# Will this change to a Trainium2 kernel pass its check?

The kernel runs 3 model parts in a row (internvit, dcn, santa) on the 8 cores of one Trainium2 chip. It is written with Tile and Bass and kept as a source tree under src/, which a build step joins into one file. The check builds it, runs it in the instruction-level simulator with the race detector on, and compares the outputs with a reference. The source before the change passes.

## The change

~~~diff
--- a/src/common/exchange.py
+++ b/src/common/exchange.py
@@ -3,36 +3,45 @@
 from concourse import mybir
 from concourse.replica_groups import get_cc_xor_peer_info, get_hbm_peer
 from src.common.types import CORES, GROUPS
+class Group:
+    def __init__(self, sem):
+        self.sem, self.broadcasts, self.single, self.sources = sem, 0, Counter(), []
 class Line:
     def __init__(self, tc, cc):
-        self.tc, self.cc, self.used, self.sent, self.sources = tc, cc, 0, None, []
-        self.broadcasts, self.single = 0, Counter()
+        self.tc, self.cc, self.used = tc, cc, 0
+        self.keep_count()
     def _sem(self):
         self.used += 1
         return self.cc.sems[self.used - 1]
     def keep_count(self):
-        self.sent = self._sem()
+        before, self.sent = getattr(self, "sent", None), Group(self._sem())
+        return before
+    def settle(self, group=None):
+        g = group or self.sent
+        if g.single:
+            for arm in self.tc.SwitchCoreId([mybir.EngineType.Pool], n=128):
+                self.cc.wait_inc(g.sem, g.broadcasts + g.single[arm.logical], acquire_for_writing=g.sources, block_collective=True)
+        else:
+            self.cc.wait_inc(g.sem, g.broadcasts, acquire_for_writing=g.sources, block_collective=True)
+        g.broadcasts, g.single, g.sources = 0, Counter(), []
     def _broadcast(self, out, mine, **pattern):
-        sem = self._sem()
-        if self.sent:
-            self.broadcasts += self.tc.nc.gpsimd.remote_dma_broadcast_local_sem_inc
-            self.sources.append(mine)
-        return sem, self.cc.remote_dma_broadcast_einops(out, mine, remote_sem=sem, local_sem=self.sent, **pattern)
+        sem, g = self._sem(), self.sent
+        g.broadcasts += self.tc.nc.gpsimd.remote_dma_broadcast_local_sem_inc
+        g.sources.append(mine)
+        return sem, self.cc.remote_dma_broadcast_einops(out, mine, remote_sem=sem, local_sem=g.sem, **pattern)
     def _single(self, arm, to, out, mine, sem):
-        if self.sent:
-            self.single[arm] += bin(to["dma_engine_mask"]).count("1")
-        self.cc.remote_dma(out, mine, remote_sem=sem, local_sem=self.sent, **to)
-    def gather(self, out, mine, pattern, **wait):
+        g = self.sent
+        g.single[arm] += bin(to["dma_engine_mask"]).count("1")
+        self.cc.remote_dma(out, mine, remote_sem=sem, local_sem=g.sem, **to)
+    def gather(self, out, mine, pattern):
         sem, inc = self._broadcast(out[:], mine[:], repeat=pattern)
-        self.cc.wait_inc(sem, inc, acquire=[out[:]], **wait)
-    def meet(self, flags, flag):
-        self.gather(flags, flag, "R p c -> S p R c", block_collective=True)
+        self.cc.wait_inc(sem, inc, acquire=[out[:]])
     def swap(self, out, mine, pattern):
         sem, inc = self._broadcast(out[:], mine[:], rearrange=pattern)
         self.cc.wait_inc(sem, inc, acquire=[out[:]])
     def to_sibling(self, out, mine):
         sem = self._sem()
-        self.sources += [mine] if self.sent else []
+        self.sent.sources.append(mine)
         for arm in self.tc.SwitchCoreId([mybir.EngineType.Pool], n=128):
             peer = get_hbm_peer(arm.pa)
             to = dict(pid=peer.peer_pid, routing_id=peer.peer_routing_id, dma_engine_mask=peer.peer_dma_mask)
@@ -40,7 +49,7 @@
         self.cc.wait_inc(sem, 16, acquire=[out])
     def to_first(self, *items):
         sem = self._sem()
-        self.sources += [mine for _, mine, _ in items] if self.sent else []
+        self.sent.sources += [mine for _, mine, _ in items]
         route = lambda core, rank, node: get_cc_xor_peer_info(core, rank, node_id_4=node)
         total = sum(bin(route(r, r, 0).peer_dma_mask).count("1") for r in range(1, CORES))
         for arm in self.tc.SwitchCoreId([mybir.EngineType.Pool], n=128):
@@ -52,9 +61,6 @@
                     self._single(arm.logical, to, slot(rank), mine, sem)
             else:
                 self.cc.wait_inc(sem, total * len(items), acquire=[every[:] for _, _, every in items])
-    def finish(self):
-        for arm in self.tc.SwitchCoreId([mybir.EngineType.Pool], n=128):
-            self.cc.wait_inc(self.sent, self.broadcasts + self.single[arm.logical], acquire_for_writing=self.sources, block_collective=True)
 class Exchange:
     def __init__(self, k):
         self.k = k
--- a/src/dcn/cross1.py
+++ b/src/dcn/cross1.py
@@ -63,7 +63,7 @@
         for step in (a.turn, a.statistics, a.keep):
             step()
         out, _ = share(k, f, d.parts[1], pp[1:3])
-        done = down(k, f, m, pp[3], None, range(11, 13))
+        done = down(k, f, m, pp[3], None, range(11, 14))
         out, shared = share(k, f, d.parts[2], pp[1:3], *out)
         f.finish(done, m.hid, pp[3], k.stream.slot("down2"), k.stream.slot("down3"))
         for o in out[2:]:
@@ -76,11 +76,12 @@
     b = Second(k, d, d.parts[1], pp[0][:, 0, :], pp[0][:, 1, :], pp[3][:, 0, :])
     c = Second(k, d, d.parts[2], pp[1][:, 0, :], pp[1][:, 1, :], pp[3][:, 1, :])
     with k.flows.section("dcn_others") as f:
-        k.stream.issue(f, "sd3", share_b(k, f, m, pp[3]))
+        share_b(k, f, m, pp[3])
         turned = turn_own(k, f, m.y0A, m.y0rA, s.every0["A"], pp[1][:, 1, :])
         b.within(f).product()
         b.total()
         b.hidden()
+        k.stream.issue(f, "sd3", b.summed)
         c.within(f).product()
         for mark in (b.z, b.summed):
             f.finish(mark, pp[0])
--- a/src/dcn/finish.py
+++ b/src/dcn/finish.py
@@ -36,7 +36,7 @@
         bank = [pp[0][:, i, 0:P].bitcast(BF16).rearrange("p (m q) -> p m q", m=2) for i in range(2)]
         ready = normalize(k, f, d, p)
         made = [deep(k, f, d, p, b, pp[1][:, b, :], ready) for b in range(2)]
-        done = down(k, f, m, pp[3], None, range(13, 16))
+        done = down(k, f, m, pp[3], None, range(14, 16))
         f.finish(done, m.hid, pp[3], k.stream.slot("down3"))
         for b, (m, z) in enumerate(made):
             f.pe.wait(m)
--- a/src/dcn/plan.py
+++ b/src/dcn/plan.py
@@ -8,13 +8,11 @@
     **parts("x1", lambda n, b: [2, 8 * n], F32, 57344, 63488, 62464),
     **parts("x1h", lambda n, b: [2, 8 * n], BF16, 65536, 66304, 67072),
     **parts("h1", lambda n, b: [2, 8 * n], BF16, 67584, 68352, 44544),
-    "flag": ([1], F32, 69120),
     "gn": ([256], BF16, 69632),
     "bn": ([256], BF16, 70144),
     "bd3": ([256], BF16, 70656),
     "pk2": ([128], BF16, 72192),
     "cols2": ([47], F32, 72448),
-    "flags": ([8, 1], F32, 76256),
     **parts("stall", lambda n, b: [8, b, 6], F32, 76512, 76896, 73152),
     "st3": ([2, 6], F32, 77280),
     **parts("st", lambda n, b: [b, 6], F32, 77376, 77440, 77344),
@@ -22,11 +20,13 @@
     **parts("rs", lambda n, b: [b], F32, 77568, 77600, 77792),
     "bc0": ([2], F32, 77728),
     **parts("h2all", lambda n, b: [8, 8 * n], BF16, 79872, 82944, 86016),
+    "d2gotA": ([8, 192], BF16, 82944),
 }
+OVER_WO = parts("x1all", lambda n, b: [8, 2, 8 * n], BF16, 0, 6144, 12288)
 OVER_UP = {
-    **parts("x1all", lambda n, b: [8, 2, 8 * n], BF16, 0, 6144, 12288),
-    **parts("d2got", lambda n, b: [8, 8 * n], BF16, 16384, 19456, 22528),
-    **parts("d2p", lambda n, b: [8, 8 * n], BF16, 24576, 27648, 30720),
+    "d2gotB": ([8, 192], BF16, 0),
+    "d2gotC": ([8, 128], BF16, 3072),
+    **parts("d2p", lambda n, b: [8, 8 * n], BF16, 5120, 8192, 11264),
 }
 OVER_C0 = {
     **parts("x2", lambda n, b: [2, 8 * n], F32, 0, 1536, 3072),
@@ -37,6 +37,6 @@
     **parts("y1", lambda n, b: [b, 256], BF16, 40960, 41984, 43008),
     **parts("h2", lambda n, b: [8 * n], BF16, 43520, 43904, 44288),
     "xpC": ([1, 256], F32, 63488),
-    "y1T": ([2, 192], BF16, 49152),
+    "y1T": ([2, 192], BF16, 71168),
 }
 
--- a/src/internvit/attend.py
+++ b/src/internvit/attend.py
@@ -81,7 +81,7 @@
         for to, part in pieces:
             ins = nc.vector.tensor_mul(to, part(mix), part(rc))
         self.mixfree[s % 2] = f.dve.tick(ins)
-    def stage(self, f, s, ahead, before=None, between=None):
+    def stage(self, f, s, ahead, before=None, between=None, late=0):
         if before is not None:
             self.invert(f, s - 1, 0)
         for kb in range(cfg.KB):
@@ -91,7 +91,7 @@
                 self.invert(f, s - 1, 1)
             if ahead and kb in UNITS_AT:
                 self.max_unit(f, s + 1, UNITS_AT.index(kb))
-            if before is not None and kb == 0:
+            if before is not None and kb == late:
                 self.divide(f, s - 1, before)
             for work in (between or {}).get(kb, ()):
                 work()
--- a/src/internvit/half_b.py
+++ b/src/internvit/half_b.py
@@ -21,14 +21,15 @@
         banks = [pair[:, 0, 0:256].rearrange("p (k q) -> p k q", k=4) for pair in (pp[0], pp[3])]
         f.dve.wait(xb)
         half = lambda i: [lambda: a.project(banks[i], range(4 * i, 4 * i + 4)), lambda: a.residual(range(4 * i, 4 * i + 4))]
-        att.stage(f, 3, False, v.mixb, {2: half(0), 4: half(1), 7: [a.mean]})
-        a.center()
+        att.stage(f, 3, False, v.mixb, {0: half(0), 2: half(1), 5: [a.mean, a.center], 7: [a.variance]}, 1)
         att.invert(f, 3, 0)
-        a.variance(lambda: att.invert(f, 3, 1))
+        att.invert(f, 3, 1)
+        a.finish()
         att.divide(f, 3, v.mixb)
-        k.stream.issue(f, "su3", f.pe.tick(warm(k, pp[3][:, 0, :], 96)))
-        a.finish()
         a.carry()
+        k.stream.issue(f, "su3", att.mixfree[1])
+        warm(k, pp[3][:, 0, :], 48)
+        f.pe.tick(warm(k, pp[3][:, 0, :], 1))
         f.finish(att.mixfree[1], v.mixb, v.rc, pp[1])
         f.finish(att.exps[att.blocks - 1], pp[2])
         f.finish(a.projected, k.stream.slot("wo0"), k.stream.slot("wo1"))
--- a/src/internvit/mlp.py
+++ b/src/internvit/mlp.py
@@ -48,9 +48,6 @@
         f.finish(done, m.hid, pp[3], k.stream.slot("down0"), k.stream.slot("down1"))
         f.finish(up.done[3], m.hB, *(k.stream.slot(f"up{j}") for j in range(4)))
         f.finish(up.out[3], m.hid, k.late.cols, pp[0], pp[1])
-def used_up(k, flag):
-    with k.flows.section("vit_used_up") as f:
-        f.finish(f.pool.tick(k.nc.gpsimd.memset(flag[:], 1.0)), flag)
 def share_a(k, f, m, pair, done, carried):
     nc = k.nc
     out = pair[:].rearrange("p b (m q) -> p (b m) q", m=4)
@@ -78,7 +75,6 @@
         act.append(f.act.tick(ins))
     f.finish(dve[1], m.cB, pair, k.late.cols)
     f.finish(act[1], m.sB, pair, k.late.cols)
-    return dve[0]
 def total_a(k, m):
     with k.flows.section("vit_total_A") as f:
         for p, q in PARTS.items():
--- a/src/internvit/plan.py
+++ b/src/internvit/plan.py
@@ -55,9 +55,9 @@
     "y0AB": ([8, 24], BF16, 59776),
     "y0AC": ([8, 16], BF16, 60160),
     "y0A": ([8, 64], BF16, 60416),
-    "y0rA": ([512], BF16, 59392),
+    "y0rA": ([512], BF16, 61440),
     "y0B": ([8, 64], BF16, 60416),
-    "y0rB": ([512], BF16, 61440),
+    "y0rB": ([512], BF16, 59392),
     "hB": ([2, 8, 64], BF16, 67584),
     "ob": ([8], F32, 77664),
     "db": ([8], F32, 77696),
--- a/src/santa/plan.py
+++ b/src/santa/plan.py
@@ -9,22 +9,23 @@
     "bd": ([256], BF16, 72640),
 }
 OVER_Y = {"every0A": ([8, 512], BF16, 0)}
-OVER_UP = {
+OVER_X1 = {
     "yall": ([8, 2, 192], BF16, 0),
     "every1B": ([8, 2, 256], BF16, 6144),
-    "st3all": ([8, 2, 6], F32, 16384),
-    "mv": ([2, 2], F32, 16768),
-    "rs": ([2], F32, 16800),
-    "every1C": ([8, 1, 256], BF16, 16896),
-    "tt": ([4, 192], F32, 24576),
-    "hid": ([8, 192], BF16, 27648),
-    "res": ([2, 192], BF16, 30720),
+}
+OVER_UP = {
+    "every1C": ([8, 1, 256], BF16, 0),
+    "hid": ([8, 192], BF16, 8192),
+    "res": ([2, 192], BF16, 13760),
+    "st3all": ([8, 2, 6], F32, 13312),
+    "mv": ([2, 2], F32, 13696),
+    "rs": ([2], F32, 13728),
 }
 OVER_SLOTS = {
     6: {"got0": ([8, 192], BF16, 0), "got1": ([8, 192], BF16, 3072)},
     7: {"every0B": ([8, 512], BF16, 0)},
     8: {"h": ([16, 192], BF16, 0)},
     11: {"every1A": ([8, 2, 256], BF16, 0)},
-    12: {f"every2{h}{i}": ([8, 128], BF16, 2048 * (2 * "ab".index(h) + i)) for h in "ab" for i in range(2)},
+    12: {"tt": ([4, 192], F32, 0)} | {f"every2{h}{i}": ([8, 128], BF16, 2048 * (2 * "ab".index(h) + i)) for h in "ab" for i in range(2)},
 }
 
--- a/src/schedule.py
+++ b/src/schedule.py
@@ -17,24 +17,24 @@
     ln1.padding(k, v)
     with k.x.line(SEMS, [t[:] for t in tiles]) as line:
         internvit(k, line, v, m, d, s, att)
-        tokens(k, line, m, d, s, dcn(k, line, m, d, s))
+        tokens(k, line, m, d, s, *dcn(k, line, m, d, s))
 def internvit(k, line, v, m, d, s, att):
     ln1.statistics(k, v, lambda f, *ready: qkv.prepare(k, f, v, *ready))
     line.gather(v.srall[0 : ln1.ROWS], v.sr[0 : ln1.ROWS], "R p c -> S p R c")
     enter.run(k, v, att)
     enter.to_owners(line, v.mixa, v.gotA)
+    line.settle()
     half_b.run(k, v, m, att)
+    line.to_sibling(m.hA[:, 1], m.hA[:, 0])
     enter.to_owners(line, v.mixb, v.gotB)
-    line.to_sibling(m.hA[:, 1], m.hA[:, 0])
     vmlp.first(k, v, m, lambda f: weights.fold(k, f), lambda f: small_loads(k, f, d, s))
     line.to_sibling(m.hB[:, 1], m.hB[:, 0])
+    line.settle()
     line.to_sibling(m.gA[:], m.sA[:])
     vmlp.second_up(k, m)
     vmlp.total_a(k, m)
     for p in d.parts:
         line.gather(p.yT, getattr(m, "y0A" + p.name), "R p j q -> S p R j q")
-    vmlp.used_up(k, d.flag)
-    line.meet(d.flags, d.flag)
 def dcn(k, line, m, d, s):
     a, b, c = d.parts
     x1 = lambda p: line.gather(p.x1all, p.x1h, "R p m c -> S p R m c")
@@ -48,12 +48,12 @@
     finish.run_a(k, d, m, s)
     line.gather(s.st3all[0 : a.rows], d.st3[0 : a.rows], "R p b c -> S p R b c")
     line.gather(s.yall, d.y1T, "R p m t -> S p R m t")
+    tokens_sent = line.keep_count()
     d2(c)
-    line.keep_count()
     others = cross1.others(k, d, m, s)
     line.to_sibling(m.gB[:], m.sB[:])
     h2(b)
-    return others
+    return others, tokens_sent
 def small_loads(k, f, d, s):
     b_down = k.ins[santa.N + "b_down"]
     weights.load_columns(k, f, d)
@@ -65,10 +65,11 @@
 def own_rows(s, m, half):
     every = s.every0[half]
     return lambda r: every[:, r], getattr(m, "y0r" + half)[:], every
-def tokens(k, line, m, d, s, others):
+def tokens(k, line, m, d, s, others, sent):
     a, b, c = d.parts
     smlp.run_up(k, s, *others)
     line.gather(c.h2all, c.h2, "R p c -> S p R c")
+    line.settle(sent)
     for p in (b, c):
         line.gather(p.stall[0 : p.rows], p.st[0 : p.rows], "R p b c -> S p R b c")
     line.to_first(rows(s, a), own_rows(s, m, "A"))
@@ -90,5 +91,5 @@
         y2 = ((s.every2a[i], P, s.y2a[i]), (s.every2b[i], 64, s.y2b[i]))
         line.to_first(*((lambda r, e=every, n=n: e[0:n, r], y[0:n], every) for every, n, y in y2))
         store(k, s, f"2.{i}")
-    line.finish()
+    line.settle()
 
--- a/src/setup.py
+++ b/src/setup.py
@@ -8,7 +8,7 @@
 from src.internvit import plan as vplan
 from src.santa import config as santa
 from src.santa import plan as splan
-SLOTS = [*range(19), 0, 1, 9]
+SLOTS = [*range(19), 2, 3, 9]
 def setup(k):
     sem, ins = k.tc.alloc_semaphore, k.ins
     some = lambda name, n: [sem(f"{name}{i}") for i in range(n)]
@@ -17,8 +17,8 @@
     k.stream.plan(vit.loads(ins) + dcn.loads(ins) + santa.loads(ins), SLOTS)
     place, over = k.arena.place, k.arena.over_slots
     v, m, d, s = place("vit", vplan.ENTER), place("mlp", vplan.MLP), place("dcn", dplan.PLACES), place("santa", splan.PLACES)
-    more = [(d, place("dcn2", dplan.LATER)), (d, over("dcn3", dplan.OVER_UP, 2, 4)), (d, over("dcn4", dplan.OVER_C0, 10))]
-    more += [(s, place("santa2", splan.OVER_Y)), (s, over("santa3", splan.OVER_UP, 2, 4))]
+    more = [(d, place("dcn2", dplan.LATER)), (d, over("dcn3", dplan.OVER_UP, 4, 2)), (d, over("dcn4", dplan.OVER_C0, 10)), (d, over("dcn5", dplan.OVER_WO, 0, 2))]
+    more += [(s, place("santa2", splan.OVER_Y)), (s, over("santa3", splan.OVER_UP, 4, 2)), (s, over("santa4", splan.OVER_X1, 0, 2))]
     more += [(s, over(f"santa_{n}", places, n)) for n, places in splan.OVER_SLOTS.items()]
     for layer, tensors in more:
         vars(layer).update(vars(tensors))
@@ -32,5 +32,5 @@
     return v, m, d, s
 def arrivals(v, m, d, s):
     parts = [getattr(p, n) for n in ("yT", "x1all", "d2got", "stall", "h2all") for p in d.parts]
-    return [v.srall, v.gotA, v.gotB, *(getattr(m, n + h) for n in "hg" for h in "AB"), d.flags, *parts, s.st3all, s.yall, *s.every0.values(), *s.every1.values(), s.got0, s.got1, *s.every2a, *s.every2b]
+    return [v.srall, v.gotA, v.gotB, *(getattr(m, n + h) for n in "hg" for h in "AB"), *parts, s.st3all, s.yall, *s.every0.values(), *s.every1.values(), s.got0, s.got1, *s.every2a, *s.every2b]
 
~~~

## Review

The change adds settles to src/schedule.py and moves a send and keep_count there. In which order do the sections, gathers and sends of the kernel run before the change?

~~~text
$ cat -n src/schedule.py | sed -n '1,80p'
1	import concourse.bass as bass
2	from src.common.types import P
3	from src.dcn import cross0, cross1, finish, weights
4	from src.internvit import enter, half_b, ln1, qkv
5	from src.internvit import mlp as vmlp
6	from src.internvit.attend import Attend
7	from src.outputs import store
8	from src.santa import config as santa
9	from src.santa import mlp as smlp
10	from src.santa.down import reduce
11	from src.setup import arrivals, setup
12	SEMS = 34
13	def run(k):
14	    v, m, d, s = setup(k)
15	    pp, tiles = k.arena.pp, arrivals(v, m, d, s)
16	    att = Attend(k, v, (pp[0], pp[3]), [pp[2][:, i, :] for i in range(2)], [pp[1][:, i, :] for i in range(2)])
17	    ln1.padding(k, v)
18	    with k.x.line(SEMS, [t[:] for t in tiles]) as line:
19	        internvit(k, line, v, m, d, s, att)
20	        tokens(k, line, m, d, s, dcn(k, line, m, d, s))
21	def internvit(k, line, v, m, d, s, att):
22	    ln1.statistics(k, v, lambda f, *ready: qkv.prepare(k, f, v, *ready))
23	    line.gather(v.srall[0 : ln1.ROWS], v.sr[0 : ln1.ROWS], "R p c -> S p R c")
24	    enter.run(k, v, att)
25	    enter.to_owners(line, v.mixa, v.gotA)
26	    half_b.run(k, v, m, att)
27	    enter.to_owners(line, v.mixb, v.gotB)
28	    line.to_sibling(m.hA[:, 1], m.hA[:, 0])
29	    vmlp.first(k, v, m, lambda f: weights.fold(k, f), lambda f: small_loads(k, f, d, s))
30	    line.to_sibling(m.hB[:, 1], m.hB[:, 0])
31	    line.to_sibling(m.gA[:], m.sA[:])
32	    vmlp.second_up(k, m)
33	    vmlp.total_a(k, m)
34	    for p in d.parts:
35	        line.gather(p.yT, getattr(m, "y0A" + p.name), "R p j q -> S p R j q")
36	    vmlp.used_up(k, d.flag)
37	    line.meet(d.flags, d.flag)
38	def dcn(k, line, m, d, s):
39	    a, b, c = d.parts
40	    x1 = lambda p: line.gather(p.x1all, p.x1h, "R p m c -> S p R m c")
41	    d2 = lambda p: line.swap(p.d2got, p.d2p, "R p s c -> s p R c")
42	    st = lambda p: line.gather(p.stall[0 : p.rows], p.st[0 : p.rows], "R p b c -> S p R b c")
43	    h2 = lambda p: line.gather(p.h2all, p.h2, "R p c -> S p R c")
44	    cross0.run(k, d)
45	    x1(a), d2(a), x1(b)
46	    cross1.run_a(k, d, m)
47	    h2(a), st(a), x1(c), d2(b)
48	    finish.run_a(k, d, m, s)
49	    line.gather(s.st3all[0 : a.rows], d.st3[0 : a.rows], "R p b c -> S p R b c")
50	    line.gather(s.yall, d.y1T, "R p m t -> S p R m t")
51	    d2(c)
52	    line.keep_count()
53	    others = cross1.others(k, d, m, s)
54	    line.to_sibling(m.gB[:], m.sB[:])
55	    h2(b)
56	    return others
57	def small_loads(k, f, d, s):
58	    b_down = k.ins[santa.N + "b_down"]
59	    weights.load_columns(k, f, d)
60	    own = [(s.bd[:, P * i : P * i + P], b_down[bass.ds(k.spid * P + 1024 * i, P)]) for i in range(2)]
61	    f.finish(weights.load_rows(k, f, d, *own), s.bd)
62	def rows(s, p):
63	    every = s.every1[p.name]
64	    return lambda r: every[0 : p.rows, r], p.y1[0 : p.rows], every
65	def own_rows(s, m, half):
66	    every = s.every0[half]
67	    return lambda r: every[:, r], getattr(m, "y0r" + half)[:], every
68	def tokens(k, line, m, d, s, others):
69	    a, b, c = d.parts
70	    smlp.run_up(k, s, *others)
71	    line.gather(c.h2all, c.h2, "R p c -> S p R c")
72	    for p in (b, c):
73	        line.gather(p.stall[0 : p.rows], p.st[0 : p.rows], "R p b c -> S p R b c")
74	    line.to_first(rows(s, a), own_rows(s, m, "A"))
75	    vmlp.total_b(k, m)
76	    smlp.own_rows(k, s, m)
77	    line.to_first(own_rows(s, m, "B"))
78	    for what in ("1A", "0A", "0B"):
79	        store(k, s, what)
80	    smlp.run_down(k, s)
~~~

Lines 36 and 37 of src/schedule.py show a flag gather after the three yT gathers, which the change drops; line 52 shows keep_count called once. The change splits the final send count into groups, and src/schedule.py did not show how wait_inc works. In which file and lines of lib/concourse are wait_inc and block_collective defined?

~~~text
$ grep -rnE 'def wait_inc|block_collective|acquire_for_writing|def remote_dma|remote_dma_broadcast_local_sem_inc' lib/concourse
(library or docs, not printed)
~~~

The search pointed to lib/concourse/tile.py lines 607 to 806 for the collective rules and wait_inc. What must be settled before a source is written again, according to lines 590 to 668?

~~~text
$ cat -n lib/concourse/tile.py | sed -n '590,668p'
(library or docs, not printed)
~~~

The change edits SLOTS in src/setup.py, but the key order of the loads has not been shown. What is the order of keys in the internvit load list?

~~~text
$ cat -n src/internvit/config.py | sed -n '1,17p'
1	N = "internvit_"
2	D, HID = 1024, 2048
3	KB = D // 128
4	POS = 1024
5	HALVES = 2
6	HALF = POS // HALVES
7	HEADS, HEAD = 2, 64
8	OWN = 64
9	EPS = 1e-6
10	SCALE = HEAD**-0.5
11	LATE = [N + n for n in ("ls_a", "b_o", "g_m", "b_m", "b_up", "b_down", "ls_m")]
12	def loads(ins):
13	    rows = lambda n: ins[N + n].rearrange("(k p) c -> p k c", p=128)
14	    out = [(f"wo{j}", [(rows("w_o")[:, 4 * j : 4 * j + 4, :], (4, D))]) for j in range(2)]
15	    out += [(f"up{j}", [(rows("w_up")[:, 4 * (j % 2) : 4 * (j % 2) + 4, D * (j // 2) : D * (j // 2) + D], (4, D))]) for j in range(4)]
16	    out += [(f"down{j}", [(rows("w_down")[:, 4 * j : 4 * j + 4, :], (4, D))]) for j in range(4)]
17	    return out
~~~

The change removes the flag gather and moves down group 13 from src/dcn/finish.py to src/dcn/cross1.py. Which engines in src/internvit/mlp.py write sA and sB?

~~~text
$ cat -n src/internvit/mlp.py | sed -n '1,80p'
1	from src.dcn.parts import COLUMNS as PARTS
2	from src.internvit import config as cfg
3	from src.internvit.feed import Up, down
4	from src.internvit.norm2 import Half
5	from src.common.types import ACT, ALU, GELU, LOG_EXP, wide
6	def first(k, v, m, fold, beside):
7	    nc, pp = k.nc, k.arena.pp
8	    k.pid = nc.vector.partition_id()
9	    with k.flows.section("vit_mlp_a") as f:
10	        nc.scalar.preload_act_table_set(GELU)
11	        b = Half(k, f, v, m, "B", pp[3][:, 1, 0:128], f.dve)
12	        up = Up(k, f, m, "A")
13	        for g in range(4):
14	            up.part(g)
15	            up.gelu(g)
16	            if g == 1:
17	                o = b.project(pp[3][:, 0, :].rearrange("p (k q) -> p k q", k=8))
18	                f.finish(o, v.gotB, k.stream.slot("wo0"), k.stream.slot("wo1"))
19	                b.residual()
20	                f.sp.wait(o, b.x2m)
21	                beside(f)
22	            if g == 2:
23	                b.mean()
24	                b.center()
25	        nc.scalar.preload_act_table_set(LOG_EXP)
26	        b.variance()
27	        b.finish()
28	        b.carry()
29	        fold(f)
30	        nc.scalar.preload_act_table_set(GELU)
31	        f.finish(up.done[3], m.hA, *(k.stream.slot(f"up{j}") for j in range(4)))
32	        f.finish(b.rsm, pp[3], k.c.eps6)
33	        f.finish(b.sqm, m.xhB)
34	        f.finish(b.varied, m.xhB, m.sqB, m.rsB, k.c.ones)
35	        f.finish(b.carried, m.rsB, m.cB, m.x2B, v.xb, m.db)
36	        f.finish(up.out[3], pp[0], pp[1])
37	        done = down(k, f, m, pp[2], up.out)
38	        share_a(k, f, m, pp[2], done, b.carried)
39	        f.finish(done, m.hid, *(k.stream.slot(f"down{j}") for j in range(4)))
40	def second_up(k, m):
41	    pp = k.arena.pp
42	    with k.flows.section("vit_up_b") as f:
43	        up = Up(k, f, m, "B")
44	        for g in range(4):
45	            up.part(g)
46	            up.gelu(g)
47	        done = down(k, f, m, pp[3], up.out, range(8))
48	        f.finish(done, m.hid, pp[3], k.stream.slot("down0"), k.stream.slot("down1"))
49	        f.finish(up.done[3], m.hB, *(k.stream.slot(f"up{j}") for j in range(4)))
50	        f.finish(up.out[3], m.hid, k.late.cols, pp[0], pp[1])
51	def used_up(k, flag):
52	    with k.flows.section("vit_used_up") as f:
53	        f.finish(f.pool.tick(k.nc.gpsimd.memset(flag[:], 1.0)), flag)
54	def share_a(k, f, m, pair, done, carried):
55	    nc = k.nc
56	    out = pair[:].rearrange("p b (m q) -> p (b m) q", m=4)
57	    ls = wide(k.late.block(cfg.N + "ls_m", cfg.KB), cfg.OWN)
58	    c, x2, s = m.cA, m.x2A, m.sA
59	    f.dve.wait(done, carried)
60	    sent = f.dve.tick(nc.vector.tensor_mul(s[:], out[:, :, 64:128], ls))
61	    f.finish(sent, s)
62	    t = f.dve.tick(nc.vector.tensor_mul(c[:], out[:, :, 0:64], ls))
63	    f.dve.wait(t)
64	    o = f.dve.tick(nc.vector.tensor_add(c[:], c[:], x2[:]))
65	    f.finish(o, c, x2, pair, k.late.cols)
66	    return sent
67	def share_b(k, f, m, pair):
68	    nc, dve, act = k.nc, [], []
69	    for bank in (0, 1):
70	        mine, his = slice(4 * bank, 4 * bank + 4), range(4 - 4 * bank, 8 - 4 * bank)
71	        out = [pair[:, i, :].rearrange("p (m q) -> p m q", m=4) for i in (bank, 1 - bank)]
72	        f.dve.wait(*act)
73	        ls = wide(k.late.block(cfg.N + "ls_m", cfg.KB)[:, mine], cfg.OWN)
74	        dve.append(f.dve.tick(nc.vector.tensor_mul(m.cB[:, mine, :], out[0][:, :, 0:64], ls)))
75	        f.act.wait(*dve[:bank])
76	        for i, j in enumerate(his):
77	            ins = nc.scalar.activation(m.sB[:, j, :], out[1][:, i, 64:128], ACT.Identity, scale=k.late.col(cfg.N + "ls_m", j))
78	        act.append(f.act.tick(ins))
79	    f.finish(dve[1], m.cB, pair, k.late.cols)
80	    f.finish(act[1], m.sB, pair, k.late.cols)
~~~

The change brings down group 13 into src/dcn/cross1.py and moves the issue of sd3 within that file. Where in the sections of that file do down and the issue of sd3 stand?

~~~text
$ cat -n src/dcn/cross1.py | sed -n '1,80p'
1	from src.dcn import config as cfg
2	from src.dcn.cross0 import product, share
3	from src.dcn.rows import turn_own
4	from src.internvit.feed import down
5	from src.internvit.mlp import share_b
6	from src.common.norm import statistics
7	from src.common.pe import accumulate, turn
8	from src.common.types import ACT, ALU, LOG_EXP, P
9	class Second:
10	    def __init__(self, k, d, p, product_bank, sum_bank, rows_bank):
11	        self.k, self.d, self.p = k, d, p
12	        self.z1, self.z2, self.turned = p.two(product_bank), sum_bank[:, 0 : p.n], rows_bank[0 : p.rows, 0 : 256 * p.blocks]
13	    def within(self, f):
14	        self.f = f
15	        return self
16	    def product(self, *free):
17	        k, f, p = self.k, self.f, self.p
18	        f.pe.wait(*free)
19	        self.z = product(k, f, self.z1, k.stream.view("c1"), lambda j: p.x1all[:, j // 2, j % 2, :], 16)
20	        f.finish(self.z, p.x1all, k.stream.slot("c1"))
21	    def evacuate(self):
22	        k, f, p, nc = self.k, self.f, self.p, self.k.nc
23	        f.dve.wait(self.z)
24	        for m in range(2):
25	            t = f.dve.tick(nc.vector.scalar_tensor_tensor(p.x2[:, m, :], self.z1[:, m, :], k.tail.col(cfg.N + "b_c1", m), p.own[:, m, :], ALU.add, ALU.mult))
26	        f.dve.wait(t)
27	        self.read = t
28	        self.crossed = f.dve.tick(nc.vector.tensor_add(p.x2[:], p.x2[:], p.x1[:]))
29	        f.finish(self.crossed, p.x1, p.own, p.x2, self.d.cols2)
30	    def total(self, *free):
31	        k, f, p = self.k, self.f, self.p
32	        f.pe.wait(*free)
33	        self.shares = f.pe.tick(accumulate(k, self.z2, ((k.c.ident[:], p.d2got[:, r, :]) for r in range(8))))
34	        f.finish(self.shares, p.d2got)
35	    def hidden(self):
36	        k, f, p = self.k, self.f, self.p
37	        f.act.wait(self.shares)
38	        self.summed = f.act.tick(k.nc.scalar.activation(p.h2[:], self.z2, ACT.Relu, bias=k.tail.col(cfg.N + "b_d2", 0)))
39	        f.finish(self.summed, p.h2, self.d.cols2)
40	    def turn(self, *free):
41	        k, f, p = self.k, self.f, self.p
42	        f.pe.wait(self.crossed, *free)
43	        out = [self.turned[:, 256 * b + P * m : 256 * b + P * m + P] for b in range(p.blocks) for m in range(2)]
44	        self.rows = f.pe.tick(turn(k, out, [p.x2[:, m, p.block(b)] for b in range(p.blocks) for m in range(2)], exact=True))
45	        f.finish(self.rows, p.x2, k.c.identf)
46	    def statistics(self):
47	        k, f, p = self.k, self.f, self.p
48	        self.taken = statistics(k, f, p.st[0 : p.rows], self.turned, p.blocks, self.rows)
49	        f.finish(self.taken, p.st)
50	    def keep(self):
51	        k, f, p = self.k, self.f, self.p
52	        f.act.wait(self.rows, self.taken)
53	        self.kept = f.act.tick(k.nc.scalar.copy(p.xp[0 : p.rows].rearrange("p b c -> p (b c)"), self.turned))
54	        f.finish(self.kept, p.xp)
55	def run_a(k, d, m):
56	    pp = k.arena.pp
57	    with k.flows.section("dcn_second_a") as f:
58	        k.nc.scalar.preload_act_table_set(LOG_EXP)
59	        a = Second(k, d, d.parts[0], pp[0][:, 0, :], pp[0][:, 1, :], pp[0][:, 0, :]).within(f)
60	        for step in (a.product, a.evacuate, a.total, a.hidden):
61	            step()
62	        down(k, f, m, pp[3], None, range(8, 11))
63	        for step in (a.turn, a.statistics, a.keep):
64	            step()
65	        out, _ = share(k, f, d.parts[1], pp[1:3])
66	        done = down(k, f, m, pp[3], None, range(11, 13))
67	        out, shared = share(k, f, d.parts[2], pp[1:3], *out)
68	        f.finish(done, m.hid, pp[3], k.stream.slot("down2"), k.stream.slot("down3"))
69	        for o in out[2:]:
70	            f.finish(o, pp[1], pp[2])
71	        for mark in (a.summed, a.kept):
72	            f.finish(mark, pp[0])
73	        f.finish(shared, k.stream.slot("d23"), k.c.ident)
74	def others(k, d, m, s):
75	    pp = k.arena.pp
76	    b = Second(k, d, d.parts[1], pp[0][:, 0, :], pp[0][:, 1, :], pp[3][:, 0, :])
77	    c = Second(k, d, d.parts[2], pp[1][:, 0, :], pp[1][:, 1, :], pp[3][:, 1, :])
78	    with k.flows.section("dcn_others") as f:
79	        k.stream.issue(f, "sd3", share_b(k, f, m, pp[3]))
80	        turned = turn_own(k, f, m.y0A, m.y0rA, s.every0["A"], pp[1][:, 1, :])
~~~

The hazards are d2pB under the santa hid tile, and the up slots losing the flag. The new santa hid tile has offset 8192 over slots 4 and 5, where the diff puts d2pB, and its send becomes untracked. What does src/santa/mlp.py run in run_up before the settle of the earlier group?

~~~text
$ cat -n src/santa/mlp.py | sed -n '1,45p'
1	import concourse.bass as bass
2	from src.dcn.rows import turn_own
3	from src.santa.down import down
4	from src.santa.up import Norm, spread, up
5	def run_up(k, s, b, c):
6	    pp, nc = k.arena.pp, k.nc
7	    with k.flows.section("santa_up") as f:
8	        def evacuate():
9	            b.within(f).evacuate()
10	            c.within(f).evacuate()
11	        def statistics():
12	            b.statistics()
13	            c.statistics()
14	        def keep():
15	            b.keep()
16	            c.keep()
17	        rows = spread(k, f, s, pp[2], evacuate)
18	        norm = Norm(k, f, s, rows, pp[2])
19	        c.total()
20	        c.hidden()
21	        b.turn()
22	        c.turn()
23	        f.pe.wait(c.summed)
24	        banks = [pp[i // 2][:, i % 2, :].rearrange("p (m q) -> p m q", m=2) for i in range(4)]
25	        hid = up(k, f, s, norm, banks, statistics, keep)
26	        blocks = s.yall[:].rearrange("p r m t -> p (r m) t")
27	        for i in range(2):
28	            m = f.dve.tick(nc.vector.tensor_copy(s.res[:, i : i + 1, :], blocks[:, bass.ds(k.pid + 8 * i, 1), :]))
29	        f.finish(m, s.res, s.yall)
30	        f.finish(c.kept, pp[3])
31	        f.finish(norm.last, pp[2], s.mv, s.st3all)
32	        f.finish(norm.h[15], s.tt, s.rs, k.c.eps5)
33	        f.finish(hid[-1], pp[0], pp[1], s.hid, k.tail.cols)
34	        f.end(s.h, k.c.identf, k.c.ident, *(k.stream.slot(f"su{j}") for j in range(4)), lanes=("pe",))
35	def own_rows(k, s, vm):
36	    with k.flows.section("vit_rows") as f:
37	        f.finish(turn_own(k, f, vm.y0B, vm.y0rB, s.every0["B"], k.arena.pp[2][:, 0, :]), k.arena.pp[2])
38	def run_down(k, s):
39	    pp = k.arena.pp
40	    with k.flows.section("santa_down") as f:
41	        banks = [pp[2 + i // 2][:, i % 2, :] for i in range(4)]
42	        z, last = down(k, f, s, banks)
43	        for m in last:
44	            f.finish(m, pp[2], pp[3])
45	        f.finish(z, s.hid, *(k.stream.slot(f"sd{j}") for j in range(4)))
~~~

The writer of the santa hid tile has not been shown by name yet. Which engine writes hid and tt in src/santa/up.py, and after which waits?

~~~text
$ cat -n src/santa/up.py | sed -n '1,52p'
1	from src.santa import config as cfg
2	from src.common.norm import aggregate, inverse_root
3	from src.common.types import ACT, ALU, GELU, P
4	def spread(k, f, s, bank, beside):
5	    nc, c = k.nc, k.c
6	    m = aggregate(k, f, [s.mv[0:96, b, :] for b in range(2)], [s.st3all[0:96, :, b, :] for b in range(2)])
7	    r = inverse_root(k, f, s.rs[0:96], s.mv[0:96, :, 1], c.eps5[0:96], m)
8	    nc.scalar.preload_act_table_set(GELU)
9	    beside()
10	    f.pe.wait(m, r)
11	    for i in range(2):
12	        for b in range(2):
13	            col = s.mv[0:96, b, 0:1] if i == 0 else s.rs[0:96, b : b + 1]
14	            ins = nc.tensor.matmul(bank[:, i, 96 * b : 96 * b + 96], col.broadcast_to([96, P]), c.identf[0:96, 0:96], start=b == 0, stop=b == 1, skip_group_check=True)
15	    return f.pe.tick(ins)
16	class Norm:
17	    def __init__(self, k, f, s, spread, rows):
18	        self.k, self.f, self.s, self.spread, self.rows, self.h = k, f, s, spread, rows, {}
19	    def block(self, j):
20	        k, f, s, nc = self.k, self.f, self.s, self.k.nc
21	        t = s.tt[:, j % 4, :]
22	        f.dve.wait(self.spread, self.h.get(j - 4))
23	        m = f.dve.tick(nc.vector.tensor_tensor(t, s.yall[:, j // 2, j % 2, :], self.rows[:, 0, 0:192], ALU.subtract))
24	        f.dve.wait(m)
25	        m = self.last = f.dve.tick(nc.vector.tensor_tensor(t, t, self.rows[:, 1, 0:192], ALU.mult))
26	        f.act.wait(m)
27	        self.h[j] = f.act.tick(nc.scalar.activation(s.h[:, j, :], t, ACT.Identity, bias=k.tail.col(cfg.N + "b_m", j), scale=k.tail.col(cfg.N + "g_m", j)))
28	def up(k, f, s, norm, banks, between, behind):
29	    nc = k.nc
30	    w = [k.stream.view(f"su{j}") for j in range(4)]
31	    def mul(m, j):
32	        return nc.tensor.matmul(banks[m // 2][:, m % 2, 0:192], w[j // 4][:, j % 4, m * P : (m + 1) * P], s.h[:, j, :], start=j == 0 and m % 2 == 0, stop=j == 15, skip_group_check=True)
33	    for j in range(12):
34	        norm.block(j)
35	        if j == 3:
36	            between()
37	        f.pe.wait(norm.h[j])
38	        for m in range(8):
39	            mul(m, j)
40	    for j in range(12, 16):
41	        norm.block(j)
42	    behind()
43	    out = []
44	    for bank in range(4):
45	        for m in (2 * bank, 2 * bank + 1):
46	            for j in range(12, 16):
47	                f.pe.wait(norm.h[j])
48	                ins = mul(m, j)
49	        f.act.wait(f.pe.tick(ins))
50	        for m in (2 * bank, 2 * bank + 1):
51	            out.append(f.act.tick(nc.scalar.activation(s.hid[:, m, :], banks[bank][:, m % 2, 0:192], ACT.Gelu_apprx_tanh, bias=k.tail.col(cfg.N + "b_up", m))))
52	    return out
~~~

src/santa/mlp.py lines 17 to 33 and src/santa/up.py line 51 name no h2allB before ACT writes hid; that write meets d2pB sends counted only by a later settle. Does the race detector order such reads by anything else, such as queue order?

~~~text
$ grep -rnE 'queue|ring|source|descriptor|local_sem|happens|arriv|remote' lib/concourse/race_detector.pyi
(library or docs, not printed)
~~~

The santa hid write might still follow the sends through data that peers return, and finish.run_a is a section in between. Which arrived tiles does src/dcn/finish.py read in run_a and in its later function?

~~~text
$ cat -n src/dcn/finish.py | sed -n '1,62p'
1	from src.internvit.feed import down
2	from src.common.norm import aggregate, inverse_root
3	from src.common.pe import accumulate, blocks, turn
4	from src.common.types import ALU, BF16, LOG_EXP, P
5	def normalize(k, f, d, p):
6	    nc, r = k.nc, slice(0, p.rows)
7	    xp, mv, rs = p.xp[r], p.mv[r], p.rs[r]
8	    m = aggregate(k, f, [mv[:, b, :] for b in range(p.blocks)], [p.stall[r, :, b, :] for b in range(p.blocks)])
9	    root = inverse_root(k, f, rs, mv[:, :, 1], k.c.eps5[r], m)
10	    f.dve.wait(m)
11	    for b in range(p.blocks):
12	        ins = nc.vector.scalar_tensor_tensor(xp[:, b, :], xp[:, b, :], mv[:, b, 0:1], d.gn[r], ALU.subtract, ALU.mult)
13	    return f.dve.tick(ins), root
14	def deep(k, f, d, p, b, bank, ready, *free):
15	    w3, out, r = k.stream.view("d23", 1), bank[0 : p.rows, 0:256], slice(0, p.rows)
16	    f.pe.wait(*free)
17	    biases = [(k.c.ident[:, r], t[:]) for t in (d.bn, d.bd3)]
18	    z = f.pe.tick(accumulate(k, out, biases + [(p.h2all[:, j, p.block(b)], w3[:, j, :]) for j in range(8)]))
19	    f.dve.wait(z, *ready)
20	    return f.dve.tick(k.nc.vector.scalar_tensor_tensor(p.y1[r, b, :], p.xp[r, b, :], p.rs[r, b : b + 1], out, ALU.mult, ALU.add)), z
21	def keep(k, f, p, every, made):
22	    f.dve.wait(made)
23	    m = f.dve.tick(k.nc.vector.tensor_copy(every[0 : p.rows, 0], p.y1[0 : p.rows]))
24	    f.finish(m, every, p.y1)
25	def rows(k, f, d, p, banks, every):
26	    ready = normalize(k, f, d, p)
27	    for b in range(p.blocks):
28	        m, z = deep(k, f, d, p, b, banks[b], ready)
29	    f.finish(m, p.xp, p.stall, p.mv, p.rs, d.gn, p.y1)
30	    f.finish(z, p.h2all, d.bn, d.bd3, k.c.ident, k.stream.slot("d23"))
31	    keep(k, f, p, every, m)
32	    return m
33	def run_a(k, d, m, s):
34	    nc, pp, p = k.nc, k.arena.pp, d.parts[0]
35	    with k.flows.section("dcn_tokens") as f:
36	        bank = [pp[0][:, i, 0:P].bitcast(BF16).rearrange("p (m q) -> p m q", m=2) for i in range(2)]
37	        ready = normalize(k, f, d, p)
38	        made = [deep(k, f, d, p, b, pp[1][:, b, :], ready) for b in range(2)]
39	        done = down(k, f, m, pp[3], None, range(13, 16))
40	        f.finish(done, m.hid, pp[3], k.stream.slot("down3"))
41	        for b, (m, z) in enumerate(made):
42	            f.pe.wait(m)
43	            t = f.pe.tick(turn(k, [bank[b][:, i, 0:96] for i in range(2)], blocks(p.y1[0:96, b, :], 2)))
44	            f.dve.wait(m)
45	            sm = f.dve.tick(nc.vector.bn_stats(d.st3[0:96, b, :], p.y1[0:96, b, :]))
46	            f.act.wait(t)
47	            ym = f.act.tick(nc.scalar.copy(d.y1T[:, :, p.block(b)], bank[b][:, :, 0:96]))
48	        f.finish(sm, d.st3)
49	        f.finish(ym, d.y1T, pp[0])
50	        f.finish(m, pp[1], p.xp, p.stall, p.mv, p.rs, d.gn, k.c.eps5)
51	        f.finish(sm, p.y1)
52	        f.finish(t, p.y1, k.c.ident)
53	        f.finish(z, p.h2all, d.bn, d.bd3, k.stream.slot("d23"))
54	        keep(k, f, p, s.every1["A"], m)
55	def run_others(k, d, s):
56	    pp = k.arena.pp
57	    with k.flows.section("dcn_rows") as f:
58	        k.nc.scalar.preload_act_table_set(LOG_EXP)
59	        c = rows(k, f, d, d.parts[2], [pp[3][:, 0, :]], s.every1["C"])
60	        b = rows(k, f, d, d.parts[1], [pp[2][:, i, :] for i in range(2)], s.every1["B"])
61	        f.finish(c, pp[3])
62	        f.finish(b, pp[2], k.c.eps5)
~~~

The loss of the flag gather leaves d2gotB and st3all arriving over up2 and up3, so the order of cross0 behind the up products matters. Which banks does src/dcn/cross0.py use, and where does share write d2pB?

~~~text
$ cat -n src/dcn/cross0.py | sed -n '1,74p'
1	import concourse.bass as bass
2	from src.dcn import config as cfg
3	from src.dcn import weights
4	from src.common.pe import accumulate
5	from src.common.types import ACT, ALU, BF16, P
6	def product(k, f, bank, w, rhs, n):
7	    for m in range(2):
8	        ins = accumulate(k, bank[:, m, :], ((w[:, j, m * P : (m + 1) * P], rhs(j)) for j in range(n)))
9	    return f.pe.tick(ins)
10	class First:
11	    def __init__(self, k, f, d, p, before=None):
12	        self.k, self.f, self.d, self.p, self.before = k, f, d, p, before
13	        self.z = [p.two(k.arena.pp[2][:, j, :]) for j in range(2)]
14	        self.rhs = lambda j: p.yT[:, :, j, :]
15	    def cross(self, ready):
16	        k, f, d, p, nc = self.k, self.f, self.d, self.p, self.k.nc
17	        own = f.dve.tick(nc.vector.tensor_copy(p.own[:].rearrange("p m (r q) -> p r m q", r=8), p.yT[:, :, bass.ds((k.pid % 4) * 2, 2), :]))
18	        f.pe.wait(self.before and self.before.crossed)
19	        m = product(k, f, self.z[0], k.stream.view("c0"), self.rhs, 8)
20	        f.dve.wait(m, own, ready)
21	        for x1 in (p.x1h, p.x1):
22	            for j in range(2):
23	                ins = nc.vector.scalar_tensor_tensor(x1[:, j, :], self.z[0][:, j, :], d.bc0[:, j : j + 1], p.own[:, j, :], ALU.add, ALU.mult)
24	            self.crossed = f.dve.tick(ins)
25	            f.finish(self.crossed, x1)
26	        f.finish(self.crossed, p.own)
27	        return m
28	    def deep(self, ready):
29	        k, f, p, nc = self.k, self.f, self.p, self.k.nc
30	        f.pe.wait(self.before and self.before.hidden)
31	        m = product(k, f, self.z[1], k.stream.view("d1"), self.rhs, 8)
32	        f.act.wait(m, ready)
33	        for j in range(2):
34	            ins = nc.scalar.activation(p.h1[:, j, :], self.z[1][:, j, :], ACT.Relu, bias=k.tail.col(cfg.N + "b_d1", j))
35	        self.hidden = f.act.tick(ins)
36	        f.finish(self.hidden, p.h1)
37	        f.finish(m, p.yT)
38	        return m
39	def share(k, f, p, pairs, *ready):
40	    nc, w, out = k.nc, k.stream.view("d23", 0), []
41	    f.pe.wait(*ready)
42	    for g in range(4):
43	        bank = p.two(pairs[g // 2][:, g % 2, :])
44	        for m in range(2):
45	            c = (2 * g + m) * P
46	            ins = accumulate(k, bank[:, m, :], ((w[:, j, c : c + P], p.h1[:, j, :]) for j in range(2)))
47	        shared = f.pe.tick(ins)
48	        lane, copy = ((f.dve, nc.vector.tensor_copy), (f.act, nc.scalar.copy))[g % 2]
49	        lane.wait(shared)
50	        out.append(lane.tick(copy(p.d2p[:, 2 * g : 2 * g + 2, :], bank)))
51	    for m in out[2:]:
52	        f.finish(m, p.d2p)
53	    f.finish(shared, p.h1)
54	    return out, shared
55	def run(k, d):
56	    pp = k.arena.pp
57	    with k.flows.section("dcn_first") as f:
58	        const = weights.columns(k, f, d, pp[0][:, 0, :].bitcast(BF16))
59	        a = First(k, f, d, d.parts[0])
60	        a.cross(const)
61	        a.deep(const)
62	        b = First(k, f, d, d.parts[1], a)
63	        b.cross(const)
64	        out, shared = share(k, f, a.p, pp[0:2], a.hidden, const)
65	        b.deep(const)
66	        c = First(k, f, d, d.parts[2], b)
67	        z0, z1 = c.cross(const), c.deep(const)
68	        f.finish(z0, k.stream.slot("c0"))
69	        f.finish(z1, k.stream.slot("d1"))
70	        f.finish(c.crossed, pp[2], d.bc0, d.pk2, d.cols2)
71	        f.finish(c.hidden, pp[2], d.cols2)
72	        for m in out[2:]:
73	            f.finish(m, pp[0], pp[1])
74	        f.finish(shared, k.stream.slot("d23"), k.c.ident)
~~~

The search pointed to lib/concourse/race_detector.pyi lines 92 to 141 and 188 to 220, where a ring prefix can be proven complete. Which later completions prove earlier source reads on the same ring, and known to whom?

~~~text
$ cat -n lib/concourse/race_detector.pyi | sed -n '72,150p'
(library or docs, not printed)
~~~

The detector stub has a method by which the completion of one DMA proves the reads registered up to a given position on each ring listed for it; the lines looked at do not name broadcasts. The open point is whether such a proof covers the d2pB sends before ACT writes hid. Does the check report a race on these bytes?

## Verdict

1. Each send now carries a local_sem, so Tile no longer follows when its source reads end; it is left to the kernel to announce that through wait_inc, here in settle (tile.py 632 to 645).
2. Flag gather: x1all lies over wo0 and wo1, read in vit_mlp_a. d2gotA leaves the up slots. d2gotB and st3all follow cross0, which uses pp[0] after second_up. This point is closed.
3. d2pB lies at 8192 to 11264 over slots 4 and 5; santa hid is [8,192] BF16, 3072 bytes, at 8192: the same bytes. The d2(b) send is in the group that line.settle(sent) awaits, but smlp.run_up stands before it, and ACT writes hid in up.py line 51. Before, Tile tracked that send.
4. Peers confirm d2pB through h2allB, which santa_up does not read; yall, st3all and d2gotC do not depend on a peer having received d2gotB. d2pA would be confirmed by h2allA.
5. Open: a proof by ring order in the detector was not excluded. The weightiest outcome is likely an unordered DMA read and ACT write.

Forecast: data race.

## The check

~~~text
tile_stack_internvit_dcn_santa.py: 37 modules, 1685 lines
E   concourse.bass_interp.WorkerRaceCondition: Worker process crashed during simulation: 1 (exit code 1), 2 (exit code 1), 3 (exit code 1), 4 (exit code 1), 5 (exit code 1), 6 (exit code 1), 8 (exit code 1)
E   Worker 1 raised bass_rust.RaceCondition: Single-core race (core 0)
E   WRITE(timed_kernel/santa3_hid_281) without proper synchronization with prior op READ(timed_kernel/dcn3_d2pB_269) that updates collective_0_88 to 256, but this WRITE only waited on collective_0_88 >= 80. The prior op reads the source of core 0's remote-DMA group 16: 8 of 8 directions arrived; core 0 semaphore 159: arrival value 2, this WRITE is ordered after 16; core 2 semaphore 159: arrival value 6, this WRITE is ordered after 0; core 1 semaphore 159: arrival value 6, this WRITE is ordered after 0; core 6 semaphore 159: arrival value 6, this WRITE is ordered after 0; core 3 semaphore 159: arrival value 8, this WRITE is ordered after 0; core 5 semaphore 159: arrival value 8, this WRITE is ordered after 0; core 7 semaphore 159: arrival value 8, this WRITE is ordered after 0; core 4 semaphore 159: arrival value 8, this WRITE is ordered after 0 (semaphore values counted in increments since the start of the program).
E   Prior Instruction I-2830 :  PL RemoteDMABroadcastHostgenTriggerAnt wait:S[act0]>=42 out=[dt.bfloat16@timed_kernel/dcn3_d2gotB_266_set:[[1536, 128], [1, 1536]]] in=[dt.bfloat16@timed_kernel/dcn3_d2pB_269_set:[[1536, 128], [1, 1536]]] contiguous_bytes=384 remote_sem=159 remote_sem_name=collective_16_88 local_sem_update=SyncUpdate(sync_type='semaphore', id=143, ant_name='collective_0_88', update_mode='sem-add-imm', update_value=16, update_reg=None) src_stride_d=384 src_stride_i=262144 src_stride_j=0 dst_stride_s=384 dst_stride_i=262144 dst_stride_j=0 dim_i=128 dim_j=1 dst_shared=False cce=0 cce_dtype=0 replica_group_size=8 port_peer_only=False  layer=timed_kernel
E   Current Instruction I-3424 : ACT Activation wait:S[act2]>=20 out=[dt.bfloat16@timed_kernel/santa3_hid_281_set:[[1536, 128], [1, 192]]] in=[dt.float32@pp0_set:[[1024, 128], [1, 192]], dt.float32@timed_kernel/dcn_cols2_232_set+39:[[47, 128], [1, 1]], 1, 0] func=ActivationFunctionType.Gelu_apprx_tanh  update:S[act0]++1 layer=timed_kernel
E   Prior READ AP: PhysicalAccessPattern(ap=[[1536, 128], [1, 192]], offset=0, dtype=dt.bfloat16, dynamic_ap_info=None, memref='timed_kernel/dcn3_d2pB_269', memsetref='timed_kernel/dcn3_d2pB_269_set', shape_register=None, bass_ap=None)
E   Current WRITE AP: PhysicalAccessPattern(ap=[[1536, 128], [1, 192]], offset=0, dtype=dt.bfloat16, dynamic_ap_info=None, memref='timed_kernel/santa3_hid_281', memsetref='timed_kernel/santa3_hid_281_set', shape_register=None, bass_ap=None)
E   Shadow view of prior READ:1343
E   Shadow view of current WRITE:1343
E   Prior Instruction Traceback:
E     File "test_sim_stack_internvit_dcn_santa.py", line 1161, in test_tile_stack_internvit_dcn_santa
E       _rtest()
E     File "test_sim_stack_internvit_dcn_santa.py", line 867, in test_tile_stack_internvit_dcn_santa
E       _ret = tile_stack_internvit_dcn_santa_kernel(tc, ins, outs)
E     File "src/main.py:23, in tile_stack_internvit_dcn_santa_kernel
E       schedule__run(k)
E     File "src/schedule.py:20, in schedule__run
E       schedule__tokens(k, line, m, d, s, *schedule__dcn(k, line, m, d, s))
E     File "src/schedule.py:47, in schedule__dcn
E       h2(a), st(a), x1(c), d2(b)
E     File "src/schedule.py:41, in <lambda>
E       d2 = lambda p: line.swap(p.d2got, p.d2p, "R p s c -> s p R c")
E     File "src/common/exchange.py:40, in swap
E       sem, inc = self._broadcast(out[:], mine[:], rearrange=pattern)
E     File "src/common/exchange.py:31, in _broadcast
E       return sem, self.cc.remote_dma_broadcast_einops(out, mine, remote_sem=sem, local_sem=g.sem, **pattern)
E     File "concourse/tile.py", line 989, in remote_dma_broadcast_einops
E     File "concourse/bass.py", line 830, in remote_dma_broadcast_einops
E   Current Instruction Traceback:
E     File "test_sim_stack_internvit_dcn_santa.py", line 1161, in test_tile_stack_internvit_dcn_santa
E       _rtest()
E     File "test_sim_stack_internvit_dcn_santa.py", line 867, in test_tile_stack_internvit_dcn_santa
E       _ret = tile_stack_internvit_dcn_santa_kernel(tc, ins, outs)
E     File "src/main.py:23, in tile_stack_internvit_dcn_santa_kernel
E       schedule__run(k)
E     File "src/schedule.py:20, in schedule__run
E       schedule__tokens(k, line, m, d, s, *schedule__dcn(k, line, m, d, s))
E     File "src/schedule.py:70, in schedule__tokens
...
E     File "src/santa/up.py:51, in santa_up__up
E       out.append(f.act.tick(nc.scalar.activation(s.hid[:, m, :], banks[bank][:, m % 2, 0:192], common_types__ACT.Gelu_apprx_tanh, bias=k.tail.col(santa_config__N + "b_up", m))))
E   caused by RuntimeError: in instruction I-3424: OpDebugInfo(OpDebugInfoData { op_name: None, tensorizer_id: None, filename: Some("tile_stack_internvit_dcn_santa.py"), lineno: Some(1519), bass_funcname: Some("santa_up__up"), kernel_name: Some("test_tile_stack_internvit_dcn_santa:timed_kernel"), 
E   (The other workers' errors are in this exception's `raised`, and on stderr.)
1 failed
~~~

## Finding the cause

The check reports a race: ACT writes santa3_hid while the Pool broadcast reading dcn3_d2pB is not known complete. How many workers raised a RaceCondition in check.log, and which two tiles does the error of worker 1 name?

~~~text
$ grep -rnE 'without proper synchronization|RaceCondition: ' check.log
34:bass_rust.RaceCondition: Single-core race (core 0)
104:bass_rust.RaceCondition: Single-core race (core 5)
174:bass_rust.RaceCondition: Single-core race (core 2)
244:bass_rust.RaceCondition: Single-core race (core 1)
314:bass_rust.RaceCondition: Single-core race (core 4)
384:bass_rust.RaceCondition: Single-core race (core 7)
454:bass_rust.RaceCondition: Single-core race (core 3)
520:E   concourse.bass_interp.WorkerRaceCondition: Worker process crashed during simulation: 1 (exit code 1), 2 (exit code 1), 3 (exit code 1), 4 (exit code 1), 5 (exit code 1), 6 (exit code 1), 8 (exit code 1)
521:E   Worker 1 raised bass_rust.RaceCondition: Single-core race (core 0)
522:E   WRITE(timed_kernel/santa3_hid_281) without proper synchronization with prior op READ(timed_kernel/dcn3_d2pB_269) that updates collective_0_88 to 256, but this WRITE only waited on collective_0_88 >= 80. The prior op reads the source of core 0's remote-DMA group 16: 8 of 8 directions arrived; core 0 semaphore 15
~~~

The error names schedule.py line 47 as the sender and line 70 as the writer's section. In what order do run_up, the h2allC gather, the settle of the earlier group and the sends of y1 stand in the changed src/schedule.py?

~~~text
$ cat -n src/schedule.py | sed -n '38,95p'
38	def dcn(k, line, m, d, s):
39	    a, b, c = d.parts
40	    x1 = lambda p: line.gather(p.x1all, p.x1h, "R p m c -> S p R m c")
41	    d2 = lambda p: line.swap(p.d2got, p.d2p, "R p s c -> s p R c")
42	    st = lambda p: line.gather(p.stall[0 : p.rows], p.st[0 : p.rows], "R p b c -> S p R b c")
43	    h2 = lambda p: line.gather(p.h2all, p.h2, "R p c -> S p R c")
44	    cross0.run(k, d)
45	    x1(a), d2(a), x1(b)
46	    cross1.run_a(k, d, m)
47	    h2(a), st(a), x1(c), d2(b)
48	    finish.run_a(k, d, m, s)
49	    line.gather(s.st3all[0 : a.rows], d.st3[0 : a.rows], "R p b c -> S p R b c")
50	    line.gather(s.yall, d.y1T, "R p m t -> S p R m t")
51	    tokens_sent = line.keep_count()
52	    d2(c)
53	    others = cross1.others(k, d, m, s)
54	    line.to_sibling(m.gB[:], m.sB[:])
55	    h2(b)
56	    return others, tokens_sent
57	def small_loads(k, f, d, s):
58	    b_down = k.ins[santa.N + "b_down"]
59	    weights.load_columns(k, f, d)
60	    own = [(s.bd[:, P * i : P * i + P], b_down[bass.ds(k.spid * P + 1024 * i, P)]) for i in range(2)]
61	    f.finish(weights.load_rows(k, f, d, *own), s.bd)
62	def rows(s, p):
63	    every = s.every1[p.name]
64	    return lambda r: every[0 : p.rows, r], p.y1[0 : p.rows], every
65	def own_rows(s, m, half):
66	    every = s.every0[half]
67	    return lambda r: every[:, r], getattr(m, "y0r" + half)[:], every
68	def tokens(k, line, m, d, s, others, sent):
69	    a, b, c = d.parts
70	    smlp.run_up(k, s, *others)
71	    line.gather(c.h2all, c.h2, "R p c -> S p R c")
72	    line.settle(sent)
73	    for p in (b, c):
74	        line.gather(p.stall[0 : p.rows], p.st[0 : p.rows], "R p b c -> S p R b c")
75	    line.to_first(rows(s, a), own_rows(s, m, "A"))
76	    vmlp.total_b(k, m)
77	    smlp.own_rows(k, s, m)
78	    line.to_first(own_rows(s, m, "B"))
79	    for what in ("1A", "0A", "0B"):
80	        store(k, s, what)
81	    smlp.run_down(k, s)
82	    line.swap(s.got0, s.part0, "R p s t -> s p R t")
83	    line.swap(s.got1, s.part1, "R p s t -> s p R t")
84	    finish.run_others(k, d, s)
85	    k.apid = k.nc.scalar.partition_id()
86	    for p in (c, b):
87	        line.to_first(rows(s, p))
88	        store(k, s, "1" + p.name)
89	    for i in range(2):
90	        reduce(k, s, i)
91	        y2 = ((s.every2a[i], P, s.y2a[i]), (s.every2b[i], 64, s.y2b[i]))
92	        line.to_first(*((lambda r, e=every, n=n: e[0:n, r], y[0:n], every) for every, n, y in y2))
93	        store(k, s, f"2.{i}")
94	    line.settle()
~~~

The race is on bytes 8192 to 11264 of the tiles over slots 4 and 5, and d2pA lies at 5120 to 8192. Which lines in src/ name the hid tile and d2p?

~~~text
$ grep -rnE 'd2p|s\.hid|"hid"|OVER_UP' src
src/internvit/plan.py:53:    "hid": ([16, 128], BF16, 51200),
src/schedule.py:41:    d2 = lambda p: line.swap(p.d2got, p.d2p, "R p s c -> s p R c")
src/dcn/parts.py:1:NAMES = ("yT", "own", "x1", "x1h", "h1", "d2p", "x1all", "d2got", "x2", "xp", "st", "stall", "mv", "rs", "h2", "h2all", "y1")
src/dcn/cross0.py:50:        out.append(lane.tick(copy(p.d2p[:, 2 * g : 2 * g + 2, :], bank)))
src/dcn/cross0.py:52:        f.finish(m, p.d2p)
src/dcn/plan.py:26:OVER_UP = {
src/dcn/plan.py:29:    **parts("d2p", lambda n, b: [8, 8 * n], BF16, 5120, 8192, 11264),
src/setup.py:20:    more = [(d, place("dcn2", dplan.LATER)), (d, over("dcn3", dplan.OVER_UP, 4, 2)), (d, over("dcn4", dplan.OVER_C0, 10)), (d, over("dcn5", dplan.OVER_WO, 0, 2))]
src/setup.py:21:    more += [(s, place("santa2", splan.OVER_Y)), (s, over("santa3", splan.OVER_UP, 4, 2)), (s, over("santa4", splan.OVER_X1, 0, 2))]
src/santa/down.py:10:        z = f.pe.tick(accumulate(k, bank, ((w[j // 2][:, j % 2, m * P : (m + 1) * P], s.hid[:, j, :]) for j in range(8))))
src/santa/mlp.py:33:        f.finish(hid[-1], pp[0], pp[1], s.hid, k.tail.cols)
src/santa/mlp.py:45:        f.finish(z, s.hid, *(k.stream.slot(f"sd{j}") for j in range(4)))
src/santa/plan.py:16:OVER_UP = {
src/santa/plan.py:18:    "hid": ([8, 192], BF16, 8192),
src/santa/up.py:51:            out.append(f.act.tick(nc.scalar.activation(s.hid[:, m, :], banks[bank][:, m % 2, 0:192], ACT.Gelu_apprx_tanh, bias=k.tail.col(cfg.N + "b_up", m))))
~~~

Seven workers raised a RaceCondition in check.log, the message printed for worker 1 names hid over d2pB, and the grep gives hid one writer, src/santa/up.py line 51. h2allA comes from peers that have read their d2gotA, which shows d2pA was sent. Does hid over d2pA at 5120 pass the check?

The message names the ACT write of santa3_hid (src/santa/up.py line 51) and the Pool broadcast that reads dcn3_d2pB (src/schedule.py line 47). Both are 3072 bytes at 8192 over slots 4 and 5. The change gives every send a local_sem, so Tile no longer tracks the read, and line.settle(sent) at line 72 follows smlp.run_up at line 70. The write knew collective_0 at 80 where the read raises it to 256, and was ordered after 0 on semaphore 159 of cores 1 to 7. The overlap itself is not new: before the change hid and d2pB both began at 27648 over slots 2 to 5. d2pA at 5120 to 8192 is different: a peer sends h2A after its PE read d2gotA, and PE read h2allA in finish.run_a before santa_up.

~~~diff
--- a/src/santa/plan.py
+++ b/src/santa/plan.py
@@ -15,7 +15,7 @@
 }
 OVER_UP = {
     "every1C": ([8, 1, 256], BF16, 0),
-    "hid": ([8, 192], BF16, 8192),
+    "hid": ([8, 192], BF16, 5120),
     "res": ([2, 192], BF16, 13760),
     "st3all": ([8, 2, 6], F32, 13312),
     "mv": ([2, 2], F32, 13696),
~~~

The kernel likely passes. The write of hid now falls on d2pA, whose sends to all cores are confirmed through h2allA, and it ends at 8192, where d2pB begins, so the race detector should find the write ordered and the outputs should match the reference.

~~~text
tile_stack_internvit_dcn_santa.py: 37 modules, 1685 lines
Relative error of output 0 in the simulator: 2.665e-03
Relative error of output 1 in the simulator: 4.486e-03
Relative error of output 2 in the simulator: 5.110e-03
1 passed
~~~

## Why

In the changed kernel, ACT writes the santa tile hid (src/santa/up.py line 51) on the bytes of d2pB, 8192 to 11264 over slots 4 and 5, without being ordered after the d2(b) broadcast that reads them. That send now counts on collective_0, and line.settle(sent) follows smlp.run_up in src/schedule.py. Worker 1's RaceCondition names this pair: the read raises collective_0 to 256, the write waited for 80. Moving hid alone to 5120, over d2pA, passed. That h2allA orders the write behind the d2pA send fits the source, but the runs do not isolate it, and an earlier settle was not tried.

Across these versions, hid over d2pB held while the d2pB send had no local_sem and failed with that send counted and settled after run_up, and hid over d2pA held with that same settle.

Read before the verdict: src/schedule.py:1-80, lib/concourse/tile.py:590-668, src/internvit/config.py:1-17, src/internvit/mlp.py:1-80, src/dcn/cross1.py:1-80, src/santa/mlp.py:1-45, src/santa/up.py:1-52, src/dcn/finish.py:1-62, src/dcn/cross0.py:1-74, lib/concourse/race_detector.pyi:72-150.
